# Will this change to a Trainium2 kernel pass its check?

The kernel runs 3 model parts in a row (unet, mamba780, pythia1b) on the 8 cores of one Trainium2 chip. It is written with Tile and Bass and kept as a source tree under src/, which a build step joins into one file. The check builds it, runs it in the instruction-level simulator with the race detector on, and compares the outputs with a reference. The source before the change passes.

## The change

~~~diff
--- /dev/null
+++ b/src/last.py
@@ -0,0 +1,11 @@
+from src.common import exchange
+from src.mamba import output as m_out
+from src.pythia import output as p_out
+def last(k):
+    with exchange.opened(k, [*(m_out.rows(k, tt) for tt in range(3)), p_out.gathered(k)], 4) as cc:
+        moves = [m_out.block(k, tt) for tt in range(3)] + [p_out.finish(k)]
+        exchange.gather(k, cc, moves)
+    for tt in range(3):
+        k.nc.sync.dma_start(out=k.o[1][128 * tt : 128 * tt + 128, :], in_=m_out.rows(k, tt))
+    k.nc.scalar.dma_start(out=k.o[2][:, :], in_=k.s.out2[:])
+
--- a/src/mamba/output.py
+++ b/src/mamba/output.py
@@ -27,18 +27,18 @@
         nc.vector.tensor_scalar(s.r2[:, 0:3], s.r2[:, 0:3], 1.0 / INNER, EPS, OP.mult, OP.add).then_inc(k.dve, 1)
         nc.gpsimd.wait_ge(k.dve, 2)
         nc.gpsimd.tensor_tensor(s.r2[:, 3:6], s.r2[:, 0:3], s.mhalf[:].broadcast_to([128, 3]), OP.pow).then_inc(k.pool, 1)
+def rows(k, tt):
+    return k.y1d[128 * tt : 128 * tt + 128, :]
 def block(k, tt):
     nc, s = k.nc, k.s
-    rows, y = k.y1d[128 * tt : 128 * tt + 128, :], getattr(s, f"y1_{tt}")
+    y = getattr(s, f"y1_{tt}")
     x = [s.mgall0, s.mgall1, s.mgall2]
-    with exchange.opened(k, [rows], 1) as cc:
-        done = {(k.pe, 1): [*(m[:] for m in x), s.wmo[:]], (k.dve, 1): [y[:], s.r2[:], s.xres[:], *k.whole(2 * (tt % 2))]}
-        with k.tc.tile_critical(name=f"mamba_out{tt}", done=done):
-            for c in range(24):
-                m = nc.tensor.matmul(k.bank(2 * (tt % 2), 128, OUT), lhsT=x[c % 3][:, c // 3, 128 * tt : 128 * tt + 128], rhs=s.wmo[:, c, :], start=c == 0, stop=c == 23)
-            m.then_inc(k.pe, 1)
-            nc.vector.wait_ge(k.pe, 1)
-            nc.vector.scalar_tensor_tensor(y[:], k.bank(2 * (tt % 2), 128, OUT), s.r2[:, 3 + tt : 4 + tt], s.xres[:, tt, :], OP.mult, OP.add).then_inc(k.dve, 1)
-        exchange.gather(k, cc, [(rows, y[:], "R p c -> S p (R c)", None)])
-    nc.sync.dma_start(out=k.o[1][128 * tt : 128 * tt + 128, :], in_=rows)
+    done = {(k.pe, 1): [*(m[:] for m in x), s.wmo[:]], (k.dve, 1): [y[:], s.r2[:], s.xres[:], *k.whole(2 * (tt % 2))]}
+    with k.tc.tile_critical(name=f"mamba_out{tt}", done=done):
+        for c in range(24):
+            m = nc.tensor.matmul(k.bank(2 * (tt % 2), 128, OUT), lhsT=x[c % 3][:, c // 3, 128 * tt : 128 * tt + 128], rhs=s.wmo[:, c, :], start=c == 0, stop=c == 23)
+        m.then_inc(k.pe, 1)
+        nc.vector.wait_ge(k.pe, 1)
+        nc.vector.scalar_tensor_tensor(y[:], k.bank(2 * (tt % 2), 128, OUT), s.r2[:, 3 + tt : 4 + tt], s.xres[:, tt, :], OP.mult, OP.add).then_inc(k.dve, 1)
+    return rows(k, tt), y[:], "R p c -> S p (R c)", None
 
--- a/src/pythia/output.py
+++ b/src/pythia/output.py
@@ -17,20 +17,19 @@
             v.wait_ge(k.pe, 1)
             v.tensor_copy(s.part[:], k.bank(7, 128, 16 * B)).then_inc(k.dve, 1)
         exchange.scatter(k, cc, [(s.parts8[:], s.part[:], "R p (S f) -> S p R f", None)])
+def gathered(k):
+    return k.s.out2[:].rearrange("b (r f) -> b r f", r=8)
 def finish(k):
     nc, s = k.nc, k.s
     t, v = nc.tensor, nc.vector
-    dst = s.out2[:].rearrange("b (r f) -> b r f", r=8)
-    with exchange.opened(k, [dst], 1) as cc:
-        done = {(k.pe, 1): [s.fsum[:], s.identf[:]], (k.dve, 2): [s.parts8[:], s.fsum[:], s.res[:], s.xb[:], *k.whole(5)]}
-        with k.tc.tile_critical(name="pythia_sum", done=done):
-            v.reduce_sum(s.fsum[:], s.parts8[:].rearrange("p r f -> p f r"), axis=X).then_inc(k.dve, 1)
-            t.wait_ge(k.dve, 1)
-            for n in range(2):
-                m = t.matmul(k.bank(5, B, 128, 128 * n), lhsT=s.fsum[:, B * n : B * n + B], rhs=s.identf[:], start=True, stop=True)
-            m.then_inc(k.pe, 1)
-            v.wait_ge(k.pe, 1)
-            v.tensor_tensor(s.res[:], k.bank(5, B, 256), s.xb[:], OP.add).then_inc(k.dve, 1)
-        exchange.gather(k, cc, [(dst, s.res[:], "R p f -> S p R f", None)])
-    nc.sync.dma_start(out=k.o[2][:, :], in_=s.out2[:])
+    done = {(k.pe, 1): [s.fsum[:], s.identf[:]], (k.dve, 2): [s.parts8[:], s.fsum[:], s.res[:], s.xb[:], *k.whole(5)]}
+    with k.tc.tile_critical(name="pythia_sum", done=done):
+        v.reduce_sum(s.fsum[:], s.parts8[:].rearrange("p r f -> p f r"), axis=X).then_inc(k.dve, 1)
+        t.wait_ge(k.dve, 1)
+        for n in range(2):
+            m = t.matmul(k.bank(5, B, 128, 128 * n), lhsT=s.fsum[:, B * n : B * n + B], rhs=s.identf[:], start=True, stop=True)
+        m.then_inc(k.pe, 1)
+        v.wait_ge(k.pe, 1)
+        v.tensor_tensor(s.res[:], k.bank(5, B, 256), s.xb[:], OP.add).then_inc(k.dve, 1)
+    return gathered(k), s.res[:], "R p f -> S p R f", None
 
--- a/src/schedule.py
+++ b/src/schedule.py
@@ -1,4 +1,4 @@
-from src import loads
+from src import last, loads
 from src.common import consts, stream, vectors
 from src.mamba import gates, intake as m_in, output as m_out, project as m_pr, ssd, steps, tail as m_tail
 from src.pythia import cache, heads, intake as p_in, output as p_out
@@ -49,8 +49,5 @@
     p_in.residual(k)
     p_out.down(k)
     m_out.scales(k)
-    m_out.block(k, 0)
-    p_out.finish(k)
-    m_out.block(k, 1)
-    m_out.block(k, 2)
+    last.last(k)
 
~~~

## Review

The change merges four output exchanges into one opened with count 4 in a new file src/last.py. Which files make up src/, and where do exchange, the tile table and the schedule lie?

~~~text
$ wc -l src/*
    1 src/NAME
  206 src/build.py
   33 src/common/arena.py
   76 src/common/consts.py
   25 src/common/exchange.py
   41 src/common/groupnorm.py
   29 src/common/kit.py
   28 src/common/stream.py
    2 src/common/tables.py
    8 src/common/types.py
   77 src/common/vectors.py
    6 src/common/warm.py
   47 src/loads.py
   27 src/main.py
   11 src/mamba/config.py
   22 src/mamba/gates.py
   52 src/mamba/intake.py
   43 src/mamba/output.py
   56 src/mamba/plan.py
  101 src/mamba/project.py
   78 src/mamba/ssd.py
   27 src/mamba/steps.py
   65 src/mamba/tail.py
   19 src/pythia/cache.py
    8 src/pythia/config.py
   97 src/pythia/heads.py
   52 src/pythia/intake.py
   35 src/pythia/output.py
   42 src/pythia/plan.py
   55 src/schedule.py
  105 src/unet/attention.py
    5 src/unet/config.py
   75 src/unet/conv.py
   42 src/unet/intake.py
   45 src/unet/plan.py
   53 src/unet/proj.py
   35 src/unet/qkv.py
 1729 total
~~~

The listing showed 37 files, with src/common/exchange.py at 25 lines being the helper that the change reuses. How does opened use its count argument, and what do gather and scatter wait on and increment?

~~~text
$ cat -n src/common/exchange.py | sed -n '1,25p'
1	from contextlib import contextmanager
2	from src.common.types import GROUP
3	LOCAL = 3
4	@contextmanager
5	def opened(k, outs, pieces):
6	    with k.tc.collective(replica_groups=GROUP, shared_outs=outs, sems=pieces + LOCAL) as cc:
7	        yield cc
8	def exchange(k, cc, moves, form):
9	    left, incs = k.nc.gpsimd.remote_dma_broadcast_local_sem_inc, []
10	    for n, (out, in_, pattern, sizes) in enumerate(moves):
11	        mine = cc.sems[n % LOCAL - LOCAL]
12	        if n >= LOCAL:
13	            cc.wait_inc(mine, left, acquire_for_writing=[moves[n - LOCAL][1]], block_collective=True)
14	        incs.append(cc.remote_dma_broadcast_einops(out, in_, remote_sem=cc.sems[n], sizes=sizes, local_sem=mine, **{form: pattern}))
15	    for n in range(max(0, len(moves) - LOCAL), len(moves)):
16	        cc.wait_inc(cc.sems[n % LOCAL - LOCAL], left, acquire_for_writing=[moves[n][1]], block_collective=True)
17	    for n, inc in enumerate(incs):
18	        cc.wait_inc(cc.sems[n], inc, acquire=[moves[n][0]])
19	def gather(k, cc, moves):
20	    exchange(k, cc, moves, "repeat")
21	def scatter(k, cc, moves):
22	    exchange(k, cc, moves, "rearrange")
23	def channels(pieces, a, b, cols):
24	    rows = [a[32 * r : 32 * r + 32, 0:cols] for r in range(4)] + [b[:, 0:cols]]
25	    return [(pieces[r][:, :, 0:cols], rows[r], "R (p c) f -> S (R p) c f", dict(c=2, p=16)) for r in range(5)]
~~~

Lines 5 to 18 showed that opened requests pieces plus 3 semaphores, that move 3 reuses the local semaphore of move 0 after a wait, and that remote waits come last. Hazards to test: y1 tiles and res sharing bytes, semaphore counts, opened's early claim on out2. Where does src/pythia/plan.py place res, out2, parts8, fsum and xb, and beside which other tiles?

~~~text
$ cat -n src/pythia/plan.py | sed -n '1,42p'
1	from src.common.types import BF, F32
2	TENSORS = [
3	    ("pdown", "w_unet", 0, (128, 8, 2048), BF),
4	    ("pq", "w_pythia", 0, (128, 16, 256), BF),
5	    ("pk", "w_pythia", 8192, (128, 16, 256), BF),
6	    ("pv", "w_pythia", 16384, (128, 16, 256), BF),
7	    ("pup", "w_pythia", 24576, (128, 16, 1024), BF),
8	    ("kn", "w_unet", 18432, (128, 24, 256), BF),
9	    ("po", "w_pythia", 57344, (128, 2, 2048), BF),
10	    ("kt", "w_pythia", 65536, (128, 2, 24, 128), BF),
11	    ("val", "w_mamba", 18432, (128, 24, 256), BF),
12	    ("yg", "const", 5184, (24, 2048), BF),
13	    ("lst", "const", 9280, (24, 4, 6), F32),
14	    ("lmv", "const", 9376, (24, 4), F32),
15	    ("hwa", "w_mamba", 33184, (128, 16, 24), F32),
16	    ("ha", "w_mamba", 34720, (128, 16, 24), BF),
17	    ("hwm", "w_unet", 32768, (128, 16, 24), F32),
18	    ("pn", "act", 36288, (24, 1536), BF),
19	    ("hm", "act", 39360, (128, 16, 24), BF),
20	    ("qkv", "w_mamba", 30720, (128, 6, 24), F32),
21	    ("qb", "w_mamba", 31296, (128, 2, 24), BF),
22	    ("rtmp", "w_mamba", 31392, (128, 2, 24), F32),
23	    ("prod", "w_mamba", 31584, (128, 2, 24), F32),
24	    ("st", "w_mamba", 31776, (128, 24), F32),
25	    ("pex", "w_mamba", 31872, (24, 129), F32),
26	    ("pp", "w_mamba", 32416, (24, 130), BF),
27	    ("sm", "w_mamba", 32704, (24, 4), F32),
28	    ("ptk", "w_mamba", 32736, (128, 24), BF),
29	    ("dg", "w_mamba", 32800, (24, 24), BF),
30	    ("mixf", "w_mamba", 32864, (128, 2, 24), F32),
31	    ("mixk", "w_mamba", 33056, (128, 2, 24), BF),
32	    ("hid", "w_mamba", 33152, (128, 8, 24), BF),
33	    ("up", "w_pythia", 0, (128, 8, 24), F32),
34	    ("part", "w_pythia", 768, (128, 384), F32),
35	    ("parts8", "w_pythia", 2304, (128, 8, 48), F32),
36	    ("fsum", "w_pythia", 3840, (128, 48), F32),
37	    ("xb", "w_pythia", 4064, (24, 256), F32),
38	    ("bsl", "w_pythia", 5088, (24, 2, 256), BF),
39	    ("xsl", "w_pythia", 6112, (24, 256), BF),
40	    ("res", "w_pythia", 6624, (24, 256), BF),
41	    ("out2", "w_pythia", 8192, (24, 2048), BF),
42	]
~~~

The placement of the named tiles depends on the allocator as well as on the plan. How does src/common/arena.py assign offsets, and does it allow two tiles at one address?

~~~text
$ cat -n src/common/arena.py | sed -n '1,33p'
1	from types import SimpleNamespace
2	from src.common.types import BF, F32, P
3	TOTAL = 212480
4	ZONES = {
5	    "w_unet": (0, 34560),
6	    "w_mamba": (34560, 36256),
7	    "w_pythia": (70816, 77824),
8	    "late": (148640, 12288),
9	    "const": (160928, 10752),
10	    "act": (171680, 40800),
11	}
12	SIZE = {BF: 2, F32: 4}
13	def width(shape, dtype):
14	    n = SIZE[dtype]
15	    for d in shape[1:]:
16	        n *= d
17	    return n
18	def place(nc, plans):
19	    nc.alloc_sbuf_tensor("slab_head", [P, 8], F32)
20	    base = nc.sbuf_base + (-nc.sbuf_base) % 128
21	    nc.alloc_sbuf_tensor("slab", [P, (TOTAL + 128) // 4], F32)
22	    s = SimpleNamespace()
23	    for name, zone, offset, shape, dtype in (row for plan in plans for row in plan):
24	        start, size = ZONES[zone]
25	        assert offset % 32 == 0 and offset + width(shape, dtype) <= size, (name, offset, width(shape, dtype), size)
26	        setattr(s, name, nc.alloc_sbuf_tensor_at(name, list(shape), dtype, offset=base + start + offset))
27	    return s
28	def banks(nc):
29	    out = []
30	    for b in (0, 2):
31	        pair = nc.alloc_psum_tensor(f"bank{b}", [P, 1024], F32)
32	        out += [(pair, 0), (pair, 512)]
33	    return out + [(nc.alloc_psum_tensor(f"bank{b}", [P, 512], F32), 0) for b in range(4, 8)]
~~~

The arena lays tiles at fixed offsets: out2 spans w_pythia 8192 to 12288 inside pk's 8192 to 16384. The four exchanges now sit in one collective with seven semaphores, and the hazard is what entry and exit do. Which files and lines in lib define collective, tile_critical and wait_inc?

~~~text
$ grep -rnE 'def (collective|tile_critical|wait_inc|remote_dma_broadcast_einops|manual_schedule)|class .*Collective' lib/concourse
(library or docs, not printed)
~~~

The search pointed to lib/concourse/tile.py, with collective at line 2266. How does collective claim shared_outs at entry and what does it do at exit?

~~~text
$ cat -n lib/concourse/tile.py | sed -n '2266,2345p'
(library or docs, not printed)
~~~

The docstring of _collective_alloc in lib/concourse/tile.py describes the entry barrier and runs on past the lines read. What does the barrier wait for in this core's accesses of shared_outs, and when may peers write there?

~~~text
$ cat -n lib/concourse/tile.py | sed -n '2345,2424p'
(library or docs, not printed)
~~~

The new exchange sends the y1 tiles and res into y1d rows and out2; y1d was not defined in the lines read so far. Outputs 1 and 2 are now stored after all four exchanges in traced order, and out2 through the scalar queue where sync served before. Which lines of src read or write y1d, y1t, out2, res, xb, fsum and parts8, and which open an exchange?

~~~text
$ grep -rnE 'y1d|y1t|y1_|out2|s\.res\b|s\.xb|fsum|parts8|k\.o\[|exchange\.opened' src
src/main.py:26:    k.y1d = nc.dram_tensor("y1_rows", [384, 1536], BF)
src/mamba/output.py:7:    with exchange.opened(k, [s.mg24all[:], s.ss24all[:]], 2) as cc:
src/mamba/output.py:9:    done = {(k.pe, 2): [s.mg24all[:], s.ss24all[:], s.onesf[:], s.wmo[:]], (k.dve, 2): [s.y1t[:], s.r24[:], s.xres24[:], *k.whole(6, 7)], (k.pool, 1): [s.r24[:], s.mhalf[:]]}
src/mamba/output.py:20:        nc.vector.scalar_tensor_tensor(s.y1t[:], k.bank(6, TAIL, OUT), s.r24[:, 1:2], s.xres24[:], OP.mult, OP.add).then_inc(k.dve, 1)
src/mamba/output.py:32:    rows, y = k.y1d[128 * tt : 128 * tt + 128, :], getattr(s, f"y1_{tt}")
src/mamba/output.py:34:    with exchange.opened(k, [rows], 1) as cc:
src/mamba/output.py:43:    nc.sync.dma_start(out=k.o[1][128 * tt : 128 * tt + 128, :], in_=rows)
src/mamba/project.py:91:    with exchange.opened(k, [s.bcall[:]], 1) as cc:
src/mamba/plan.py:23:    *[(f"y1_{n}", "act", 26496 + 384 * n, (128, 192), BF) for n in range(3)],
src/mamba/plan.py:47:    ("y1t", "act", 31488, (24, 192), BF),
src/mamba/ssd.py:67:    with exchange.opened(k, [d[:] for d in dst], 4) as cc:
src/pythia/intake.py:10:    with exchange.opened(k, [dst], 1) as cc:
src/pythia/intake.py:11:        exchange.gather(k, cc, [(dst, s.y1t[:], "R p f -> S p R f", None)])
src/pythia/intake.py:49:    with k.tc.tile_critical(name="pythia_residual", done={(k.dve, 2): [s.xb[:], s.bsl[:], s.xsl[:]]}):
src/pythia/intake.py:50:        nc.vector.tensor_tensor(s.xb[:], s.bsl[:, 0, :], s.bsl[:, 1, :], OP.add).then_inc(k.dve, 1)
src/pythia/intake.py:52:        nc.vector.tensor_tensor(s.xb[:], s.xb[:], s.xsl[:], OP.add).then_inc(k.dve, 1)
src/pythia/output.py:7:    with exchange.opened(k, [s.parts8[:]], 1) as cc:
src/pythia/output.py:19:        exchange.scatter(k, cc, [(s.parts8[:], s.part[:], "R p (S f) -> S p R f", None)])
src/pythia/output.py:23:    dst = s.out2[:].rearrange("b (r f) -> b r f", r=8)
src/pythia/output.py:24:    with exchange.opened(k, [dst], 1) as cc:
src/pythia/output.py:25:        done = {(k.pe, 1): [s.fsum[:], s.identf[:]], (k.dve, 2): [s.parts8[:], s.fsum[:], s.res[:], s.xb[:], *k.whole(5)]}
src/pythia/output.py:27:            v.reduce_sum(s.fsum[:], s.parts8[:].rearrange("p r f -> p f r"), axis=X).then_inc(k.dve, 1)
src/pythia/output.py:30:                m = t.matmul(k.bank(5, B, 128, 128 * n), lhsT=s.fsum[:, B * n : B * n + B], rhs=s.identf[:], start=True, stop=True)
src/pythia/output.py:33:            v.tensor_tensor(s.res[:], k.bank(5, B, 256), s.xb[:], OP.add).then_inc(k.dve, 1)
src/pythia/output.py:34:        exchange.gather(k, cc, [(dst, s.res[:], "R p f -> S p R f", None)])
src/pythia/output.py:35:    nc.sync.dma_start(out=k.o[2][:, :], in_=s.out2[:])
src/pythia/plan.py:35:    ("parts8", "w_pythia", 2304, (128, 8, 48), F32),
src/pythia/plan.py:36:    ("fsum", "w_pythia", 3840, (128, 48), F32),
src/pythia/plan.py:41:    ("out2", "w_pythia", 8192, (24, 2048), BF),
src/schedule.py:48:    k.nc.sync.dma_start(out=k.o[0][:, :], in_=k.y0d[:, 0:1280])
src/unet/proj.py:12:    with exchange.opened(k, [p[:] for p in xf], 5) as cc:
src/unet/proj.py:52:    with exchange.opened(k, [rows], 1) as cc:
src/unet/intake.py:20:    with exchange.opened(k, [p[:] for p in out], 5) as cc:
src/unet/conv.py:42:    with exchange.opened(k, [p[:] for p in out], 5) as cc:
src/unet/attention.py:95:    with exchange.opened(k, [s.mixs_all[:], s.mix0_all[:], s.mix1_all[:]], 3) as cc:
~~~

src/main.py line 26 makes y1d a plain DRAM tensor, and y1t leaves through src/pythia/intake.py line 11. y1_0 to y1_2, in act by src/mamba/plan.py line 23, and res are disjoint. Hazard: pe and dve counts across four criticals now back to back. Which lines of docs explain tile_critical, done and clearing?

~~~text
$ grep -rnE 'tile_critical|done=|critical section|alloc_sbuf_tensor_at' docs
(library or docs, not printed)
~~~

The grep pointed to docs/trainium-docs/programming-models/02-tile.md, lines 118 to 160, on critical sections with and without done. How are counts, entry waits and aliases ordered between two sections that share pe and dve?

~~~text
$ cat -n docs/trainium-docs/programming-models/02-tile.md | sed -n '116,178p'
(library or docs, not printed)
~~~

Lines 147 to 157 of 02-tile.md said counts run from each section's entry, that this core's increments of a listed semaphore wait for the preceding section's count, that later code depending on a body's use of a listed tile waits for the tile's value, and that tensors which alloc_sbuf_tensor_at put on shared bytes under different names are ordered as aliases except among the instructions within a body; that closes bank 0 reuse and the counts. How does the four-destination exchange at src/mamba/ssd.py line 67 behave?

~~~text
$ cat -n src/mamba/ssd.py | sed -n '20,78p'
20	        t.wait_ge(k.dve, MM[h])
21	        for i, (b, at, n) in enumerate(sorted(PAIRS)):
22	            m = t.matmul(k.bank(4 + h // 2 % 2, 128, n, T - n)[64 * (h % 2) : 64 * (h % 2) + 64], lhsT=s.vdt[:, b, 64 * h : 64 * h + 64], rhs=s.mm[:, h % 2, at : at + n],
23	                         start=i == 0, stop=i == 2)
24	        m.then_inc(k.pe, 1)
25	    def ss(a):
26	        t.wait_ge(k.act, SQ[a])
27	        for tt in range(3):
28	            m = t.matmul(k.bank(6, 128, 1, 3 * a + tt), lhsT=s.msq[:, 128 * tt : 128 * tt + 128], rhs=s.ones[:, 0:1], start=True, stop=True)
29	        m.then_inc(k.pe, 1)
30	    d(0), d(1), y(0), d(2), y(1), d(3), y(2), ss(0), d(4), y(3), d(5), y(4), ss(1), y(5), ss(2)
31	def scalar_engine(k):
32	    s, a = k.s, k.nc.scalar
33	    def exp(h):
34	        a.wait_ge(k.pe, D[h])
35	        if h >= 2:
36	            a.wait_ge(k.dve, MM[h - 2])
37	        a.activation(s.dx[:, h % 2, :], k.bank(2 * (h % 2), 128, 768), FN.Exp).then_inc(k.act, 1)
38	    def square(n):
39	        a.wait_ge(k.dve, W[n] + 1)
40	        if n:
41	            a.wait_ge(k.pe, SS[n - 1])
42	        a.activation(s.msq[:], s.wtmp[:], FN.Square).then_inc(k.act, 1)
43	    exp(0), exp(1), exp(2), square(0), exp(3), exp(4), square(1), exp(5), square(2)
44	def vector_engine(k):
45	    s, v = k.s, k.nc.vector
46	    def mm(h):
47	        v.wait_ge(k.act, E[h])
48	        if h >= 2:
49	            v.wait_ge(k.pe, Y[h - 2])
50	        v.tensor_mul(s.mm[:, h % 2, :], s.dx[:, h % 2, :], s.gt[:]).then_inc(k.dve, 1)
51	    def tile(n):
52	        v.wait_ge(k.pe, Y[2 * n + 1])
53	        if n:
54	            v.wait_ge(k.act, SQ[n - 1])
55	        v.scalar_tensor_tensor(s.wtmp[:], s.act3[:, n, :], s.skipv[:, n : n + 1], k.bank(4 + n % 2, 128, T), OP.mult, OP.add).then_inc(k.dve, 1)
56	        v.wait_ge(k.dve, W[n])
57	        v.tensor_mul(s.wtmp[:], s.wtmp[:], s.gate[:, n, :]).then_inc(k.dve, 1)
58	        v.wait_ge(k.dve, W[n] + 1)
59	        v.tensor_scalar(getattr(s, f"mloc{n}")[:], s.wtmp[:], s.vm[:, G_O + n : G_O + n + 1], None, OP.mult).then_inc(k.dve, 1)
60	    mm(0), mm(1), mm(2), tile(0), mm(3), mm(4), tile(1), mm(5), tile(2)
61	    v.wait_ge(k.pe, SS[2])
62	    v.tensor_copy(s.ssrow[:], k.bank(6, 128, 9)).then_inc(k.dve, 1)
63	def mix(k, loads):
64	    s = k.s
65	    dst = [s.mgall0, s.mgall1, s.mgall2, s.ssall]
66	    src = [s.mloc0, s.mloc1, s.mloc2, s.ssrow]
67	    with exchange.opened(k, [d[:] for d in dst], 4) as cc:
68	        inner = [s.dx[:], s.mm[:], s.wtmp[:], s.msq[:]]
69	        done = {(k.pe, 15): [*inner, s.sel[:], s.nsel[:], s.parts[:], s.ident[:], s.negmask[:], s.vdt[:], s.ones[:]], (k.act, 9): [*inner, *k.whole(0, 2)],
70	                (k.dve, 16): [*inner, s.gt[:], s.act3[:], s.skipv[:], s.gate[:], s.vm[:], s.ssrow[:], *k.whole(4, 5, 6)]}
71	        for n in range(3):
72	            done[(k.dve, W[n] + 2)] = [src[n][:]]
73	        with k.tc.tile_critical(name="mamba_mix", done=done):
74	            stream.issue(k, done, loads)
75	            tensor_engine(k)
76	            scalar_engine(k)
77	            vector_engine(k)
78	        exchange.gather(k, cc, [(d[:], x[:], "R p f -> S p R f", None) for d, x in zip(dst, src)])
~~~

ssd line 78 gathers four pieces. Line 157 answered for counts; the claim on out2 and y1d at entry stays open. What remains of _collective_alloc after line 2424 of lib/concourse/tile.py: what does the ready signal wait for, and may shared_outs mix DRAM and SBUF?

~~~text
$ cat -n lib/concourse/tile.py | sed -n '2422,2500p'
(library or docs, not printed)
~~~

Lines 2425 to 2491 showed the ready signal releasing shared_outs and waiting on slots. Descriptor-ring depth for the four broadcasts of one exchange and the plans not printed stay open. Does the changed kernel pass the check?

## Verdict

1. The change replaces four one-piece collectives by one with four destinations; in traced order the four sections come first, then the sends, then the output DMAs, with out2 on scalar.
2. Counts: pe and dve now pass through four sections in a row. For a listed semaphore, 02-tile.md line 157 raises each wait_ge of the section by the count at entry and holds this core's increments until the preceding section's count is complete. No semaphore race.
3. PSUM: blocks 0 and 2 share bank 0. Block 0 lists whole(0) under dve 1, so block 2's matmul waits for that value (line 153); within block 0 the vector engine waits for block 0's own pe. No cycle.
4. SBUF: y1_0 to y1_2 lie at act 26496 to 27648 and res at w_pythia 6624, disjoint. out2 at 8192 overlays pk; the first ready signal releases shared_outs, since the group is no HBM pair (tile.py 2487), and tensors which alloc_sbuf_tensor_at put on shared bytes under different names are ordered like overlapping accesses to one tensor, except among the instructions within a body (line 154). The w_pythia tiles that finish uses end at 7136 or earlier, outside out2.
5. Local slots: move 3 reuses sems[4] after a blocking wait for move 0; the tail waits for moves 1 to 3. Arrivals use sems[0] to sems[3], each acquiring its destination before the output DMA.
6. Seven slots are below the eight of the five-piece exchanges; src/mamba/ssd.py line 78 gathers four pieces likewise.
7. Still open: ring depth, and the plans not printed. Mixing DRAM and SBUF destinations met no refusal in the lines read. These weigh little; likely passes.

Forecast: passes.

## The check

~~~text
tile_stack_unet_mamba780_pythia1b.py: 36 modules, 1566 lines
Relative error of output 0 in the simulator: 3.061e-03
Relative error of output 1 in the simulator: 4.608e-03
Relative error of output 2 in the simulator: 5.405e-03
1 passed
~~~

## What the pass rests on

The check passed, with relative errors 3.061e-03, 4.608e-03 and 5.405e-03. The candidate guard is the dve value listing y in block's done, which the deferred sends now rest on. Where in lib/concourse is RaceCondition raised, and on what order of accesses?

~~~text
$ grep -rnE 'RaceCondition|vector clock|happens.before' lib/concourse
(library or docs, not printed)
~~~

The grep pointed to lib/concourse/race_detector.pyi, classes from line 41 and a docstring near line 141, without saying what order is tested. What does that stub state about how accesses are compared, and about remote reads?

~~~text
$ cat -n lib/concourse/race_detector.pyi | sed -n '70,149p'
(library or docs, not printed)
~~~

The stub lines named engine clocks (SenderClock) that travel with remote DMAs, but did not show in full how two accesses are compared. This run moves y from the dve value to the pe value in block's done. Does the Pool send of y1 then race with the vector engine's write?

In src/mamba/output.py the key (k.dve, 1) lists y, the tile that scalar_tensor_tensor writes and the gather in src/last.py reads. Tile takes from it the wait of each y1 send on the vector write. With y listed under (k.pe, 1), the listing ties the send to the matmuls and no longer to the vector write, which comes after them. The kernel should fail with a RaceCondition on a y1 tile between the vector write and the Pool send, unless the send reads first and meets stale bytes.

~~~diff
--- a/src/mamba/output.py
+++ b/src/mamba/output.py
@@ -33,7 +33,7 @@
     nc, s = k.nc, k.s
     y = getattr(s, f"y1_{tt}")
     x = [s.mgall0, s.mgall1, s.mgall2]
-    done = {(k.pe, 1): [*(m[:] for m in x), s.wmo[:]], (k.dve, 1): [y[:], s.r2[:], s.xres[:], *k.whole(2 * (tt % 2))]}
+    done = {(k.pe, 1): [*(m[:] for m in x), s.wmo[:], y[:]], (k.dve, 1): [s.r2[:], s.xres[:], *k.whole(2 * (tt % 2))]}
     with k.tc.tile_critical(name=f"mamba_out{tt}", done=done):
         for c in range(24):
             m = nc.tensor.matmul(k.bank(2 * (tt % 2), 128, OUT), lhsT=x[c % 3][:, c // 3, 128 * tt : 128 * tt + 128], rhs=s.wmo[:, c, :], start=c == 0, stop=c == 23)
~~~

The build should accept the patch, and the run likely stops with a RaceCondition naming y1_0 between the vector write and the remote send; a complaint about unwritten or conflicting bytes of y1_0 is the second possibility.

~~~text
tile_stack_unet_mamba780_pythia1b.py: 36 modules, 1566 lines
E   concourse.bass_interp.WorkerRaceCondition: Worker process crashed during simulation: 1 (exit code 1), 2 (exit code 1), 3 (exit code 1), 4 (exit code 1), 5 (exit code 1), 6 (exit code 1), 8 (exit code 1)
E   Worker 1 raised bass_rust.RaceCondition: Single-core race (core 0)
E   READ(timed_kernel/y1_0_205) without proper synchronization with prior op WRITE(timed_kernel/y1_0_205) which is DVE instruction #191, but this READ is only synchronized with DVE instructions through #190.
E   Prior Instruction I-3196 : DVE TensorScalarPtr wait:S[DMAHW2_88]>=16 out=[dt.bfloat16@timed_kernel/y1_0_205_set:[[192, 128], [1, 192]]] in=[dt.float32@bank0_set:[[1024, 128], [1, 192]], dt.float32@timed_kernel/r2_239_set+3:[[6, 128], [1, 1]], dt.bfloat16@timed_kernel/xres_204_set:[[576, 128], [1, 192]]] op0=AluOpType.mult reverse0=False op1=AluOpType.add reverse1=False apply_transpose=False is_tensor_scalar_addr=False is_scalar_tensor_tensor=True is_tensor_tensor_scan=False negate_second_output=False  update:S[dve]++1 layer=timed_kernel
E   Current Instruction I-3269 :  PL RemoteDMABroadcastHostgenTriggerAnt wait:S[monotonic_255]>=R[Pool_monotonic_255_cnt] out=[dt.bfloat16@y1_rows_set:[[1, 1], [1, 196608]]] in=[dt.bfloat16@timed_kernel/y1_0_205_set:[[192, 128], [1, 192]]] contiguous_bytes=384 remote_sem=131 remote_sem_name=collective_2_88 local_sem_update=SyncUpdate(sync_type='semaphore', id=135, ant_name='collective_6_88', update_mode='sem-add-imm', update_value=16, update_reg=None) src_stride_d=0 src_stride_i=262144 src_stride_j=0 dst_stride_s=384 dst_stride_i=3072 dst_stride_j=0 dim_i=128 dim_j=1 dst_shared=False cce=0 cce_dtype=0 replica_group_size=8 port_peer_only=False  layer=timed_kernel
E   Prior WRITE AP: PhysicalAccessPattern(ap=[[192, 128], [1, 192]], offset=0, dtype=dt.bfloat16, dynamic_ap_info=None, memref='timed_kernel/y1_0_205', memsetref='timed_kernel/y1_0_205_set', shape_register=None, bass_ap=None)
E   Current READ AP: PhysicalAccessPattern(ap=[[192, 128], [1, 192]], offset=0, dtype=dt.bfloat16, dynamic_ap_info=None, memref='timed_kernel/y1_0_205', memsetref='timed_kernel/y1_0_205_set', shape_register=None, bass_ap=None)
E   Shadow view of prior WRITE:2614
E   Shadow view of current READ:2614
E   Prior Instruction Traceback:
E     File "test_sim_stack_unet_mamba780_pythia1b.py", line 1161, in test_tile_stack_unet_mamba780_pythia1b
E       _rtest()
E     File "test_sim_stack_unet_mamba780_pythia1b.py", line 867, in test_tile_stack_unet_mamba780_pythia1b
E       _ret = tile_stack_unet_mamba780_pythia1b_kernel(tc, ins, outs)
E     File "src/main.py:27, in tile_stack_unet_mamba780_pythia1b_kernel
E       schedule__run(k)
E     File "src/schedule.py:10, in schedule__run
E       schedule__pythia(k)
E     File "src/schedule.py:52, in schedule__pythia
E       last__last(k)
E     File "src/last.py:6, in last__last
E       moves = [mamba_output__block(k, tt) for tt in range(3)] + [pythia_output__finish(k)]
E     File "src/mamba/output.py:42, in mamba_output__block
E       nc.vector.scalar_tensor_tensor(y[:], k.bank(2 * (tt % 2), 128, mamba_config__OUT), s.r2[:, 3 + tt : 4 + tt], s.xres[:, tt, :], common_types__OP.mult, common_types__OP.add).then_inc(k.dve, 1)
E   Current Instruction Traceback:
E     File "test_sim_stack_unet_mamba780_pythia1b.py", line 1161, in test_tile_stack_unet_mamba780_pythia1b
E       _rtest()
E     File "test_sim_stack_unet_mamba780_pythia1b.py", line 867, in test_tile_stack_unet_mamba780_pythia1b
E       _ret = tile_stack_unet_mamba780_pythia1b_kernel(tc, ins, outs)
E     File "src/main.py:27, in tile_stack_unet_mamba780_pythia1b_kernel
E       schedule__run(k)
E     File "src/schedule.py:10, in schedule__run
E       schedule__pythia(k)
E     File "src/schedule.py:52, in schedule__pythia
E       last__last(k)
E     File "src/last.py:7, in last__last
E       common_exchange__gather(k, cc, moves)
E     File "src/common/exchange.py:20, in common_exchange__gather
E       common_exchange__exchange(k, cc, moves, "repeat")
E     File "src/common/exchange.py:14, in common_exchange__exchange
...
E     File "concourse/bass.py", line 830, in remote_dma_broadcast_einops
E   caused by RuntimeError: in instruction I-3269: OpDebugInfo(OpDebugInfoData { op_name: None, tensorizer_id: None, filename: Some("tile_stack_unet_mamba780_pythia1b.py"), lineno: Some(56), bass_funcname: Some("common_exchange__exchange"), kernel_name: Some("test_tile_stack_unet_mamba780_pythia1b:timed_kernel"), 
E   (The other workers' errors are in this exception's `raised`, and on stderr.)
1 failed
~~~

## Why

In the changed kernel, src/last.py calls block three times and finish once before exchange.gather sends the four pieces. In src/mamba/output.py, block lists y under (k.dve, 1), the increment of the scalar_tensor_tensor that writes y. Under done=, 02-tile.md states, Tile holds code that comes after a section and depends on what its body does with a listed tile until the tile's listed value is reached. The merged kernel passed so; with only y moved to (k.pe, 1), worker 1 raised RaceCondition: the Pool send's read of y1_0 was synchronized with DVE through #190, the write being #191. The runs do not isolate the shared bank 0, the reused local semaphore or the claim on out2. Listed at the increment of its vector write, y1_0 was sent without a race before and after the merge; listed at the earlier matmul increment, it raced.

Read before the verdict: src/common/exchange.py:1-25, src/pythia/plan.py:1-42, src/common/arena.py:1-33, lib/concourse/tile.py:2266-2345, lib/concourse/tile.py:2345-2424, docs/trainium-docs/programming-models/02-tile.md:116-178, src/mamba/ssd.py:20-78, lib/concourse/tile.py:2422-2500.
